# Will this change to a Trainium2 kernel pass its check?

The kernel runs 3 model parts in a row (amd135, samvit, qwen05) on the 8 cores of one Trainium2 chip. It is written with Tile and Bass and kept as a source tree under src/, which a build step joins into one file. The check builds it, runs it in the instruction-level simulator with the race detector on, and compares the outputs with a reference. The source before the change passes.

## The change

~~~diff
--- a/src/amd135/ffn.py
+++ b/src/amd135/ffn.py
@@ -1,9 +1,12 @@
-from src.amd135.config import CHUNKS, EPS, GROUPS
+from src.amd135.config import CHUNKS, EPS, FH, GROUPS
 from src.common import ffn, norm
-from src.common.activate import Gated
+from src.common.env import P
 from src.common.ffn import OTHER, OWN
 from src.common.hidden import Hidden
-ORDER = ((OWN, 0), (OTHER, 0), (OTHER, 1), (OWN, 1))
+from src.common.matmul import HALF
+BLOCKS = FH // P
+PER = HALF // P
+ORDER = [(OWN, b) for b in range(4)] + [(OTHER, b) for b in range(BLOCKS)] + [(OWN, b) for b in range(4, BLOCKS)]
 def run(env, l, talk, xb, window, meanwhile):
     a, pre = env.arena, f"a{l}."
     hT, st = [a[f"{pre}h{i}T"] for i in range(2)], [a[f"{pre}fst{i}"] for i in range(2)]
@@ -18,11 +21,10 @@
     meanwhile()
     env.stream.hold(hT[OTHER][:, 0, :])
     env.stream.open(window)
-    weights = lambda g: [env.stream.get(f"{pre}w_{n}{g}") for n in ("gate", "up")]
-    two = lambda n: [a[f"{pre}{n}{i}"] for i in range(2)]
-    Hidden(env, pre[:-1], ORDER, weights, Gated(env, two("silu"), two("hid"), st), hT, hidT, ((2, 3), (0, 1)), (4, 5)).run()
+    weights = lambda b: [(env.stream.get(f"{pre}w_{n}{b // PER}"), slice(b % PER * P, (b % PER + 1) * P)) for n in ("gate", "up")]
+    Hidden(env, pre[:-1], ORDER, weights, hT, hidT, st).run()
     env.stream.free(*(f"{pre}w_{n}{g}" for g in range(GROUPS) for n in ("gate", "up")))
     down = [env.stream.get(f"{pre}w_down{g}") for g in range(GROUPS)]
-    ffn.finish(env, talk, pre[:-1], xb, hidT, down, (6, 2), last=True)
+    ffn.finish(env, talk, pre[:-1], xb, hidT, st, down, (4, 2), last=True)
     env.stream.free(*(f"{pre}w_down{g}" for g in range(GROUPS)))
 
--- a/src/amd135/plan.py
+++ b/src/amd135/plan.py
@@ -39,8 +39,8 @@
             *(b(f"h{i}T", (P, CHUNKS, P), BF16, (ffn, qkv)[i], ffn) for i in range(2)),
             *(b(f"fst{i}", (P, 16), F32, (ffn, qkv)[i], ffn) for i in range(2)),
             *(b(f"hid{i}T", (P, FH // P, P), BF16, ffn) for i in range(2)),
-            *(b(f"silu{i}", (P, 512), BF16, ffn) for i in range(2)),
-            *(b(f"hid{i}", (P, 512), BF16, ffn) for i in range(2)),
+            *(b(f"bent{i}", (P, P), BF16, ffn) for i in range(2)),
+            *(b(f"{n}{i}", (P, P), F32, ffn) for n in ("gate", "diag", "wide") for i in range(2)),
             b("there", (P, D), F32, ffn),
             b("back", (P, D), F32, qkv, f"a{l + 1}.qkv" if l + 1 < LAYERS else "s.qkv"),
         ]
--- a/src/common/activate.py
+++ b/src/common/activate.py
@@ -1,39 +1,3 @@
-from src.common.env import ACT, ALU
-from src.common.matmul import HALF
 def ready(env, function):
     env.act.activation(env.arena["c.tiny"][:], env.consts.ones[:, :1], function)
-class Gated:
-    def __init__(self, env, silu, hid, scales):
-        self.env, self.silu, self.hid, self.scales = env, silu, hid, scales
-        self.read, self.tiles = [], [*silu, *hid, *scales]
-    def step(self, flow, k, who, g, ps, marks, hid_free):
-        silu, hid, scale = self.silu[k % 2], self.hid[k % 2], self.scales[who][:, 1:2]
-        if k >= 2:
-            flow.wait("act", self.read[k - 2][1])
-        flow.wait("act", marks[0])
-        acted = ("act", flow.mark("act", self.env.act.activation(silu[:], ps[0][:], ACT.Silu, scale=scale)))
-        if hid_free:
-            flow.wait("dve", hid_free)
-        flow.wait("dve", marks[1], acted)
-        mul = self.env.dve.scalar_tensor_tensor(out=hid[:], in0=ps[1][:], scalar=scale, in1=silu[:], op0=ALU.mult, op1=ALU.mult)
-        done = ("dve", flow.mark("dve", mul))
-        self.read.append((acted, done))
-        return done
-class Gelu:
-    def __init__(self, env, pre, hid, bias):
-        self.env, self.pre, self.hid, self.bias = env, pre, hid, bias
-        self.read, self.tiles = [], [*pre, *hid, bias]
-        self.acted = []
-    def step(self, flow, k, who, g, ps, marks, hid_free):
-        pre, hid = self.pre[k % 2], self.hid[k % 2]
-        if k >= 2:
-            flow.wait("dve", self.acted[k - 2])
-        flow.wait("dve", marks[0])
-        add = self.env.dve.tensor_tensor(out=pre[:], in0=ps[0][:], in1=self.bias[:, g * HALF : (g + 1) * HALF], op=ALU.add)
-        self.read.append((("dve", flow.mark("dve", add)),))
-        if hid_free:
-            flow.wait("act", hid_free)
-        flow.wait("act", self.read[k][0])
-        self.acted.append(("act", flow.mark("act", self.env.act.activation(hid[:], pre[:], ACT.Gelu_apprx_tanh))))
-        return self.acted[k]
 
--- a/src/common/ffn.py
+++ b/src/common/ffn.py
@@ -1,18 +1,20 @@
+from src.common.env import ACT, ALU
 from src.common.matmul import project_banks
-from src.common.order import copy_on
 from src.common.routes import WHOLE
 OWN, OTHER = 0, 1
 def share(talk, name, mine, theirs, last=False):
     talk.send(name, lambda r: [(r ^ 1, theirs, mine)], WHOLE, last=last)
     talk.wait(name, WHOLE, [theirs])
-def finish(env, talk, pre, xb, hidT, weights, banks, last):
-    a = env.arena
+def finish(env, talk, pre, xb, hidT, scales, weights, banks, last):
+    a, scale = env.arena, [s[:, 1:2] for s in scales]
     there, back = a[f"{pre}.there"], a[f"{pre}.back"]
     for engine, (cols, ps) in zip(("act", "dve"), project_banks(env, f"{pre}.ps_down", banks[OTHER], hidT[OTHER], weights)):
-        copy_on(env, engine, there[:, cols], ps[:])
+        if engine == "act":
+            env.act.activation(there[:, cols], ps[:], ACT.Copy, scale=scale[OTHER])
+        else:
+            env.dve.tensor_scalar(out=there[:, cols], in0=ps[:], scalar1=scale[OTHER], scalar2=None, op0=ALU.mult)
     share(talk, "y", there[:], back[:], last)
-    out = project_banks(env, f"{pre}.ps_down", banks[OWN], hidT[OWN], weights)
-    for cols, ps in out:
-        env.residual.add(ps[:], cols)
+    for cols, ps in project_banks(env, f"{pre}.ps_down", banks[OWN], hidT[OWN], weights):
+        env.residual.add(ps[:], cols, scale[OWN])
     env.residual.rounded([(slice(None), back)], xb, env.pool)
 
--- a/src/common/hidden.py
+++ b/src/common/hidden.py
@@ -1,59 +1,64 @@
-from src.common.env import BF16, F32, P
-from src.common.matmul import HALF, accumulate
-from src.common.order import alternate
-BLOCKS = HALF // P
+from src.common.env import ACT, ALU, F32, P
+from src.common.ffn import OTHER, OWN
+from src.common.matmul import accumulate
+BANKS = (0, 1, 2, 3, 6)
+LAG = 3
+SPREAD = {3: OWN, 6: OTHER}
 class Hidden:
-    def __init__(self, env, pre, order, weights, activate, hT, hidT, banks, folds):
-        self.env, self.flow, self.order, self.weights, self.activate = env, env.flow, order, weights, activate
-        self.hT, self.hidT = hT, hidT
-        a, n = env.arena, len(weights(0))
-        self.ps = [[a.banks(f"{pre}.psU", b, [P, HALF], F32) for b in pair] for pair in banks]
-        self.psH = [a.banks(f"{pre}.psH", b, [P, BLOCKS, P], BF16) for b in folds]
-        assert all(len(p) == n for p in self.ps)
-        self.products, self.ready, self.folded, self.left = [], [], [], []
+    def __init__(self, env, pre, order, weights, hT, hidT, scales):
+        self.env, self.flow, self.order, self.weights = env, env.flow, order, weights
+        self.hT, self.hidT, self.scales = hT, hidT, scales
+        two = lambda n: [env.arena[f"{pre}.{n}{i}"] for i in range(2)]
+        self.gate, self.bent, self.diag, self.wide = two("gate"), two("bent"), two("diag"), two("wide")
+        self.ps = [env.arena.banks(f"{pre}.psU", b, [P, 2, P], F32) for b in BANKS]
+        self.psS = env.arena.banks(f"{pre}.psS", 7, [P, P], F32)
+        self.products, self.acted, self.done, self.spread = [], [], [], {}
     def run(self):
-        env, tiles = self.env, {}
-        ws = [w for _, g in self.order for w in self.weights(g)]
-        flat = [t for pair in self.ps for t in pair]
+        env, flow, tiles, n = self.env, self.flow, {}, len(self.order)
+        ws = list({id(w): w for _, b in self.order for w, _ in self.weights(b)}.values())
         with env.tc.tile_critical(name="hidden", done=tiles):
-            self.flow.begin()
-            for k in range(len(self.order)):
-                self._step(k)
-            self._fold(len(self.order) - 1)
-            inner = self.activate.tiles
-            shared = [*self.hidT, *self.psH]
-            tiles.update(self.flow.done({"pe": [*self.hT, *ws, *flat, *shared, *inner, env.consts.ident], "act": [*flat, *shared, *inner], "dve": [*flat, *shared, *inner]}))
-    def _step(self, k):
-        who, g = self.order[k]
-        marks = []
-        for i, w in enumerate(self.weights(g)):
-            ps = self.ps[k % 2][i]
-            if k >= 2:
-                self.flow.wait("pe", self.activate.read[k - 2][i])
-            last = accumulate(self.env, ps[:], [(self.hT[who][:, c, :], w[:, c, :]) for c in range(w.shape[1])], last=True)
+            flow.begin()
+            for k in range(n + LAG + 1):
+                if k < n:
+                    self._product(k)
+                if k in SPREAD:
+                    self._spread(SPREAD[k])
+                if 0 <= k - LAG < n:
+                    self._bend(k - LAG)
+                if k > LAG:
+                    self._multiply(k - LAG - 1)
+            inner = [*self.gate, *self.bent, *self.diag, *self.wide, *self.ps, self.psS]
+            pe, dve = [*self.hT, *ws, env.consts.ones, *inner], [env.consts.ident, *self.scales, self.hidT[OWN], *inner]
+            tiles.update(flow.done({"pe": pe, "act": inner, "dve": dve}))
+            last = max(k for k, (who, _) in enumerate(self.order) if who == OTHER)
+            tiles[flow.sems["dve"], self.done[last][1]] = [self.hidT[OTHER][:]]
+    def _product(self, k):
+        who, b = self.order[k]
+        marks, ps = [], self.ps[k % len(BANKS)]
+        if k >= len(BANKS):
+            self.flow.wait("pe", self.done[k - len(BANKS)])
+        for i, (w, cols) in enumerate(self.weights(b)):
+            last = accumulate(self.env, ps[:, i, :], [(w[:, c, cols], self.hT[who][:, c, :]) for c in range(w.shape[1])], last=True)
             marks.append(("pe", self.flow.mark("pe", last)))
-            if i == 0 and k:
-                self._fold(k - 1)
         self.products.append(marks)
-        hid_free = self.folded[k - 2] if k >= 2 else None
-        self.ready.append(self.activate.step(self.flow, k, who, g, self.ps[k % 2], marks, hid_free))
-        if k:
-            self._leave(k - 1)
-    def _fold(self, k):
-        if k >= 2:
-            self.flow.wait("pe", self.left[k - 2])
-        self.flow.wait("pe", self.ready[k])
-        hid, ps = self.activate.hid[k % 2], self.psH[k % 2]
-        for b in range(BLOCKS):
-            last = self.env.pe.transpose(ps[:, b, :], hid[:, b * P : (b + 1) * P], self.env.consts.ident[:])
-        self.folded.append(("pe", self.flow.mark("pe", last)))
-        if k == len(self.order) - 1:
-            self._leave(k)
-    def _leave(self, k):
-        who, g = self.order[k]
-        engine = alternate(k, "act", "dve")
-        self.flow.wait(engine, self.folded[k])
-        out = self.hidT[who][:, g * BLOCKS : (g + 1) * BLOCKS, :]
-        copy = self.env.act.copy if engine == "act" else self.env.dve.tensor_copy
-        self.left.append((engine, self.flow.mark(engine, copy(out, self.psH[k % 2][:]))))
+    def _spread(self, who):
+        env, flow, diag = self.env, self.flow, self.diag[who]
+        scale = self.scales[who][:, 1:2]
+        made = flow.mark("dve", env.dve.tensor_scalar(out=diag[:], in0=env.consts.ident[:], scalar1=scale, scalar2=None, op0=ALU.mult))
+        flow.wait("pe", ("dve", made), *self.spread.values())
+        put = flow.mark("pe", env.pe.matmul(self.psS[:], env.consts.ones[:], diag[:], start=True, stop=True))
+        flow.wait("act", ("pe", put))
+        self.spread[who] = ("act", flow.mark("act", env.act.copy(self.wide[who][:], self.psS[:])))
+    def _bend(self, k):
+        flow, who, gate, bent = self.flow, self.order[k][0], self.gate[k % 2], self.bent[k % 2]
+        flow.wait("dve", self.products[k][0], self.spread[who], *self.acted[k - 2 : k - 1])
+        mul = self.env.dve.tensor_tensor(out=gate[:], in0=self.ps[k % len(BANKS)][:, 0, :], in1=self.wide[who][:], op=ALU.mult)
+        scaled = ("dve", flow.mark("dve", mul))
+        flow.wait("act", scaled, *self.done[k - 2 : k - 1])
+        self.acted.append(("act", flow.mark("act", self.env.act.activation(bent[:], gate[:], ACT.Silu))))
+    def _multiply(self, k):
+        flow, (who, b) = self.flow, self.order[k]
+        flow.wait("dve", self.products[k][1], self.acted[k])
+        mul = self.env.dve.tensor_tensor(out=self.hidT[who][:, b, :], in0=self.ps[k % len(BANKS)][:, 1, :], in1=self.bent[k % 2][:], op=ALU.mult)
+        self.done.append(("dve", flow.mark("dve", mul)))
 
--- a/src/common/residual.py
+++ b/src/common/residual.py
@@ -2,8 +2,9 @@
 class Residual:
     def __init__(self, env, x):
         self.env, self.x, self.due = env, x, None
-    def add(self, term, cols=slice(None)):
-        self.env.dve.tensor_tensor(out=self.x[:, cols], in0=term, in1=self.x[:, cols], op=ALU.add)
+    def add(self, term, cols=slice(None), scale=1.0):
+        x = self.x[:, cols]
+        self.env.dve.scalar_tensor_tensor(out=x, in0=term, scalar=scale, in1=x, op0=ALU.mult, op1=ALU.add)
     def rounded(self, terms, xb, engine):
         x = self.x
         for cols, t in terms:
~~~

## Review

The change alters the PSUM banks and the flow marks that Hidden uses. Which files make up src/, so that the flow class can be opened?

~~~text
$ wc -l src/*
     1 src/NAME
   116 src/amd135/attention.py
    24 src/amd135/config.py
    27 src/amd135/ffn.py
    10 src/amd135/loads.py
    16 src/amd135/merge.py
    47 src/amd135/plan.py
    89 src/amd135/qkv.py
    14 src/amd135/rope.py
    32 src/amd135/setup.py
   206 src/build.py
    38 src/common/activate.py
    56 src/common/arena.py
    28 src/common/chain.py
    28 src/common/columns.py
    31 src/common/consts.py
    21 src/common/env.py
    60 src/common/exchange.py
    17 src/common/ffn.py
    23 src/common/flow.py
    10 src/common/handover.py
    58 src/common/hidden.py
    18 src/common/matmul.py
    26 src/common/norm.py
    10 src/common/order.py
    17 src/common/residual.py
    15 src/common/root.py
    44 src/common/routes.py
    13 src/common/softmax.py
    83 src/common/stream.py
    25 src/common/transpose.py
    17 src/main.py
    83 src/qwen05/attention.py
    17 src/qwen05/config.py
    28 src/qwen05/ffn.py
    20 src/qwen05/inputs.py
    14 src/qwen05/loads.py
    18 src/qwen05/merge.py
    22 src/qwen05/output.py
    44 src/qwen05/plan.py
    36 src/qwen05/qkv.py
    52 src/qwen05/setup.py
    78 src/samvit/attention.py
    10 src/samvit/config.py
    71 src/samvit/early.py
    66 src/samvit/ffn.py
    17 src/samvit/loads.py
    19 src/samvit/merge.py
    55 src/samvit/plan.py
    34 src/samvit/qkv.py
    47 src/samvit/setup.py
   135 src/schedule.py
    28 src/windows.py
  2114 total
~~~

The file list gave src/common/flow.py with 23 lines. How do Flow.begin, wait, mark and done count and order semaphores?

~~~text
$ cat -n src/common/flow.py | sed -n '1,23p'
1	class Flow:
2	    def __init__(self, env, name):
3	        self.env = env
4	        self.engines = {"pe": env.pe, "act": env.act, "dve": env.dve}
5	        self.sems = {n: env.tc.alloc_semaphore(f"{name}_{n}") for n in self.engines}
6	        self.begin()
7	    def begin(self):
8	        self.count = dict.fromkeys(self.engines, 0)
9	        self.seen = {n: dict.fromkeys(self.engines, 0) for n in self.engines}
10	    def mark(self, engine, ins):
11	        ins.then_inc(self.sems[engine], 1)
12	        self.count[engine] += 1
13	        return self.count[engine]
14	    def wait(self, engine, *marks):
15	        for other, count in marks:
16	            if other != engine and count > self.seen[engine][other]:
17	                self.engines[engine].wait_ge(self.sems[other], count)
18	                self.seen[engine][other] = count
19	    def follow(self, engine, ins):
20	        count = self.mark(engine, ins)
21	        self.engines[engine].wait_ge(self.sems[engine], count)
22	    def done(self, tiles):
23	        return {(self.sems[e], self.count[e]): [t[:] for t in ts] for e, ts in tiles.items()}
~~~

Hidden moves to banks 0, 1, 2, 3, 6 and 7. Which other lines take PSUM banks, and where is each flow object created or begun?

~~~text
$ grep -rnE 'banks\(|Flow\(|flow\.begin|project_banks|tile_critical|alloc_semaphore' src
src/qwen05/output.py:18:    ps = a.banks("q.psY", 0, [SEQS, CHUNKS, P], BF16)
src/qwen05/inputs.py:10:    ps = a.banks("q.psN", 1, [P, CHUNKS, MINE], F32)
src/qwen05/setup.py:47:            ps = a.banks("q.psK", 4 + (2 * b + h) % 2, [P, half, P], BF16)
src/qwen05/merge.py:10:    ps = a.banks("q.psO", 0, [P, CHUNKS, MINE], F32)
src/qwen05/attention.py:16:            turned = env.arena.banks("q.psP", 6, [P, BLOCKS // 2, MINE * KV, 32], BF16)
src/qwen05/attention.py:31:    new = a.banks("q.Sn", 4, [P, 1], F32)
src/qwen05/attention.py:38:        s.append(a.banks("q.S", n, [P, PART], F32))
src/qwen05/attention.py:57:    ps = a.banks("q.psPn", 5, [MINE, P], BF16)
src/qwen05/attention.py:67:    o = a.banks("q.O", 5, [P, MINE, G], F32)
src/qwen05/attention.py:81:    ps = a.banks("q.psI", 4, [P, MINE * G], F32)
src/qwen05/ffn.py:11:        ps[n] = a.banks(f"q.ps_{n}", 2 + i, [P, FC, SEQS], F32)
src/qwen05/ffn.py:21:    out = a.banks("q.ps_down", 4, [P, CHUNKS, SEQS], F32)
src/qwen05/qkv.py:10:    ps = a.banks("q.psQ", 2, [P, G + 1, MINE], F32)
src/qwen05/qkv.py:16:    psv = a.banks("q.psV", 3, [MINE, P], F32)
src/qwen05/qkv.py:29:    ps = a.banks("q.psR", 0, [P, G + 1, MINE], F32)
src/samvit/setup.py:41:            ps = a.banks("s.psB", k, [P, 4, P], F32)
src/samvit/merge.py:3:from src.common.matmul import project_banks
src/samvit/merge.py:16:    out = project_banks(env, "s.ps_o", 0, mixT, [env.stream.get("s.w_o")])
src/samvit/early.py:19:        self.psX = env.arena.banks("e.psX", 1, [P, CHUNKS, SEQS], F32)
src/samvit/early.py:34:        ps = env.arena.banks("e.psE", 0, [P, BLOCKS, SEQS], F32)
src/samvit/early.py:48:        ps = env.arena.banks("e.psD", 0, [P, CHUNKS, SEQS], F32)
src/samvit/early.py:60:        sem = self.env.tc.alloc_semaphore(name)
src/samvit/early.py:61:        with self.env.tc.tile_critical(name=name, done={(sem, 1): [t[:] for t in tiles]}):
src/samvit/attention.py:18:        self.s = [[a.banks("s.S", 2 * k + i, [P, 2, P], F32) for i in range(2)] for k in range(2)]
src/samvit/attention.py:19:        self.psP = [a.banks("s.psP", 4 + k, [P, 4, P], BF16) for k in range(2)]
src/samvit/attention.py:20:        self.o = a.banks("s.O", 6, [P, HEADS, E], F32)
src/samvit/ffn.py:28:        w, ps = self.env.stream.get(f"s.w_up{g}"), self.env.arena.banks("s.psU", 6 + k % 2, [P, HALF], F32)
src/samvit/ffn.py:40:        ps = self.env.arena.banks("s.psH", 5, [P, BLOCKS, P], BF16)
src/samvit/ffn.py:47:        ps, hidT = env.arena.banks("s.ps_down", BANKS[i], [P, hi - lo], F32), self.hidT[who]
src/samvit/qkv.py:29:    ps = env.arena.banks(f"s.ps_{n}", bank, [P, D], F32)
src/schedule.py:44:    env.flow = Flow(env, "flow")
src/common/transpose.py:4:    ps = env.arena.banks(name, bank, [P, len(blocks), P], BF16)
src/common/chain.py:24:        with self.env.tc.tile_critical(name=name, done=done):
src/common/chain.py:25:            self.flow.begin()
src/common/arena.py:54:    def banks(self, name, first, shape, dtype):
src/common/flow.py:5:        self.sems = {n: env.tc.alloc_semaphore(f"{name}_{n}") for n in self.engines}
src/common/stream.py:27:        self.sems = [env.tc.alloc_semaphore(f"load{i}") for i in range(DEPTH)]
src/common/stream.py:63:        with env.tc.tile_critical(name=f"load{self.count}", done={(sem, LANDED * len(pieces)): [tile[:]]}):
src/common/stream.py:71:        self.thin = self.thin or [self.env.tc.alloc_semaphore(f"thin{i}") for i in range(2)]
src/common/stream.py:72:        with self.env.tc.tile_critical(name=f"thin_{load.name}", done={(self.thin[i], LANDED * len(range(i, n, 2))): [tile[:]] for i in range(2)}):
(60 lines in all)
~~~

The change uses ones as a matmul operand and reads consts. What shape and type have ones and ident, and what are HALF, P and BANK?

~~~text
$ grep -rnE 'ones|ident|^FH|FH =|FH,|GROUPS|^HALF|HALF =|BANK|^P |P =|P, |\bD, ' src/common
src/common/transpose.py:4:    ps = env.arena.banks(name, bank, [P, len(blocks), P], BF16)
src/common/transpose.py:5:    return ps, [env.pe.transpose(ps[:, i, :], src[:, c * P : (c + 1) * P], env.consts.ident[:]) for i, c in enumerate(blocks)][0]
src/common/arena.py:2:from src.common.env import BANK, BF16
src/common/arena.py:56:        return self.psum.tile(list(shape), dtype, name=f"{name.replace('.', '_')}_{self.count}", offset=first * BANK)
src/common/stream.py:23:    return Load(name, (P, w.shape[0] // P, w.shape[1]), w.rearrange("(c p) n -> p c n", p=P))
src/common/activate.py:4:    env.act.activation(env.arena["c.tiny"][:], env.consts.ones[:, :1], function)
src/common/root.py:5:    return [*(Buf(f"c.{n}", (P, WIDTH), F32, first, last) for n in ("root0", "half")), Buf("c.root1", (P, 1), F32, first, last)]
src/common/root.py:10:    env.pool.tensor_tensor(out=env.arena["c.root1"][:], in0=env.consts.ones[:, :1], in1=one, op=ALU.pow)
src/common/consts.py:10:        b("ident", (P, P), BF16),
src/common/consts.py:11:        b("ones", (P, P), F32),
src/common/consts.py:12:        b("odd", (P, 2), F32, "s.qkv"),
src/common/consts.py:14:        b("tiny", (P, 1), F32),
src/common/consts.py:15:        b("zero", (P, 512), BF16, "a0.qkv"),
src/common/consts.py:20:        self.ident, self.ones, self.odd = (a["c." + n] for n in ("ident", "ones", "odd"))
src/common/consts.py:21:        eye = env.nc.inline_tensor(np.eye(P, dtype=np.float32).astype(mybir.dt.np(BF16)))
src/common/consts.py:22:        env.act.dma_start(out=self.ident[:], in_=eye[:, :])
src/common/consts.py:24:        env.dve.memset(self.ones[:], 1.0)
src/common/columns.py:4:    return [Buf(f"{pre}.rows", (P, P), BF16, loaded, turned), Buf(f"{pre}.cols", (P, P), F32, turned, last)]
src/common/columns.py:18:        ps = env.arena.banks(f"{self.pre}.psC", bank, [P, P], BF16)
src/common/columns.py:19:        first = env.pe.transpose(ps[:, :n], self.rows[:n, :], env.consts.ident[:n, :n])
src/common/env.py:8:P = 128
src/common/env.py:9:BANK = 2048
src/common/matmul.py:2:HALF = 512
src/common/matmul.py:15:        ps = env.arena.banks(name, bank + k, [P, hi - lo], F32)
src/common/exchange.py:5:GROUP = [list(range(CORES))]
src/common/exchange.py:58:        args = dict(replica_groups=GROUP, sems=len(names) + 2, shared_outs=[o[:] for o in outs], alternate_barrier_sems=True)
src/common/hidden.py:10:        self.ps = [[a.banks(f"{pre}.psU", b, [P, HALF], F32) for b in pair] for pair in banks]
src/common/hidden.py:11:        self.psH = [a.banks(f"{pre}.psH", b, [P, BLOCKS, P], BF16) for b in folds]
src/common/hidden.py:25:            tiles.update(self.flow.done({"pe": [*self.hT, *ws, *flat, *shared, *inner, env.consts.ident], "act": [*flat, *shared, *inner], "dve": [*flat, *shared, *inner]}))
src/common/hidden.py:48:            last = self.env.pe.transpose(ps[:, b, :], hid[:, b * P : (b + 1) * P], self.env.consts.ident[:])
~~~

Flow.wait skips same-engine marks, begin resets the counts, and done maps a semaphore and count to tiles. The change adds a second key for dve. The shared Flow semaphores serve several criticals. Which page in docs/ states the rules for done and for waits below the final count?

~~~text
$ grep -rnE 'done=|sem.*clear|clear.*sem|lower count|final count|exact count|highest count' docs
(library or docs, not printed)
~~~

The flow search showed begin in src/common/chain.py at line 25. How do its criticals reuse the same three semaphores, and do their done entries stand at final counts?

~~~text
$ cat -n src/common/chain.py | sed -n '1,28p'
1	class Chain:
2	    ENGINE = {"score": "pe", "lower": "dve", "rise": "act", "turn": "pe", "mix": "pe"}
3	    READS = {"lower": "score", "rise": "lower", "turn": "rise", "leave": "turn", "mix": "leave"}
4	    FREED = {"score": "lower", "lower": "rise", "rise": "turn", "turn": "leave", "leave": "mix"}
5	    def __init__(self, env, units, turns):
6	        self.env, self.flow, self.units, self.turns = env, env.flow, units, turns
7	        self.marks = {s: {} for s in (*self.ENGINE, "leave")}
8	    def engine(self, stage, u):
9	        return self.ENGINE.get(stage) or self.leaver(u)
10	    def leaver(self, u):
11	        raise NotImplementedError
12	    def go(self, stage, u, *more):
13	        if not 0 <= u < self.units:
14	            return
15	        e, need = self.engine(stage, u), list(more)
16	        if stage in self.READS:
17	            need.append(self.marks[self.READS[stage]][u])
18	        if stage in self.FREED and u >= self.turns[stage]:
19	            need.append(self.marks[self.FREED[stage]][u - self.turns[stage]])
20	        self.flow.wait(e, *need)
21	        self.marks[stage][u] = (e, self.flow.mark(e, getattr(self, stage)(u)))
22	    def section(self, name, order, tiles):
23	        done = {}
24	        with self.env.tc.tile_critical(name=name, done=done):
25	            self.flow.begin()
26	            order()
27	            for (engine, count), some in tiles():
28	                done.setdefault((self.flow.sems[engine], count), []).extend(t[:] for t in some)
~~~

The chain section lists many counts on one semaphore; the docs search pointed to 02-tile.md in docs/trainium-docs/programming-models, lines 118 to 173. What do those lines require of lists, shared semaphores and tiles finished before the end?

~~~text
$ cat -n docs/trainium-docs/programming-models/02-tile.md | sed -n '116,176p'
(library or docs, not printed)
~~~

The tile page showed that the values in done= count from the section's entry and that listed tiles are to be finished at their value. Where do docs/ state what the simulator does when two engines collide in one PSUM bank?

~~~text
$ grep -rnE 'PSUM_COLLISION|[Cc]ollision|bank × quadrant' docs/trainium-docs/memories
(library or docs, not printed)
~~~

bend waits for products[k][0], while the up group of the same block goes to the same bank. Which lines in lib/ detect a PE write and another engine's access to one PSUM bank?

~~~text
$ grep -rnE '[Cc]ollision|COLLISION|same.bank|psum_bank|bank.*race|race.*bank' lib/concourse
(library or docs, not printed)
~~~

The search pointed to lib/concourse/race_detector.pyi line 48, and 02-psum.md line 206 says that unordered accesses of two engines to the same quadrant of one bank raise a conflict. Does the detector decide by order or by simulated time?

~~~text
$ cat -n lib/concourse/race_detector.pyi | sed -n '1,80p'
(library or docs, not printed)
~~~

The docs search pointed to docs/trainium-docs/memories/02-psum.md lines 183 to 206 on bank collisions. Do those lines make the gate and up halves of one psU bank, read by DVE and written by PE, a conflict when only the gate group is waited for?

~~~text
$ cat -n docs/trainium-docs/memories/02-psum.md | sed -n '164,210p'
(library or docs, not printed)
~~~

The detector text decides by order and counts reads, with bytes irrelevant, so bend's wait for products[k][0] leaves the up group open. Beside the bank question, the Copy activation with a tile as scale in finish could be refused. Does src/ already use activation with Copy or a tile as scale?

~~~text
$ grep -rnE 'ACT\.Copy|ACT\.Identity|scale=|scalar_tensor_tensor' src
src/qwen05/attention.py:14:        env.act.activation(env.arena["q.probs"][:, cols], s[n][:], ACT.Exp, scale=SCALE, bias=least, accum_out=sums[:, n : n + 1])
src/qwen05/attention.py:19:            env.act.activation(sums[:, 4:5], new[:], ACT.Exp, scale=SCALE, bias=least)
src/qwen05/qkv.py:35:    env.dve.scalar_tensor_tensor(out=out, in0=qk[:, :G, :], scalar=cos, in1=t[:, :G, :], op0=ALU.mult, op1=ALU.add)
src/qwen05/qkv.py:36:    env.dve.scalar_tensor_tensor(out=a["q.kn"][:], in0=qk[:, G, :], scalar=cos, in1=t[:, G, :], op0=ALU.mult, op1=ALU.add)
src/common/transpose.py:21:        env.act.activation(dst[:, c, :], ps[0][:, i, :], ACT.Identity, scale=gain(c), bias=bias(c) if bias else 0.0)
src/common/norm.py:9:        env.act.activation(junk[:, lo:hi], xb[:, lo:hi], ACT.Square, scale=xb.shape[1] ** -0.5, accum_out=stats[:, 2 + i : 3 + i])
src/common/norm.py:22:    env.dve.scalar_tensor_tensor(out=st[:, 15:16], in0=st[:, 0:1], scalar=-1.0, in1=st[:, 14:15], op0=ALU.mult, op1=ALU.mult)
src/common/norm.py:24:    env.act.activation(xn[:, half:], x[:, half:], ACT.Identity, scale=st[:, 14:15], bias=st[:, 15:16])
src/common/activate.py:14:        acted = ("act", flow.mark("act", self.env.act.activation(silu[:], ps[0][:], ACT.Silu, scale=scale)))
src/common/activate.py:18:        mul = self.env.dve.scalar_tensor_tensor(out=hid[:], in0=ps[1][:], scalar=scale, in1=silu[:], op0=ALU.mult, op1=ALU.mult)
src/common/softmax.py:4:        out=low, in0=ps, in1=bias, scale=-scale, scalar=3.0e38, op0=ALU.add, op1=ALU.min, accum_out=least
src/common/softmax.py:7:    return env.act.activation(probs, low, ACT.Exp, scale=-1.0, bias=least, accum_out=sums)
src/amd135/qkv.py:59:            env.act.activation(self.rows[i][:, m], self.ps[n, i][:], ACT.Copy, scale=self.st[i][:, 1:2])
src/amd135/qkv.py:67:            self.env.act.activation(out, src[:, :, h], ACT.Copy, scale=self.st[i][:, 1:2])
~~~

The last lines showed that src/amd135/qkv.py line 59 already uses Copy with a tile as scale. The outstanding question is whether the gate read of a shared psU bank, ordered behind the gate group, is reported against the up group.

## Verdict

1. The change puts gate and up of one block in one psU tile of [P, 2, P] F32: 2*128*4 = 1024 bytes, inside one 2048-byte bank. The old src/common/hidden.py line 10 gave each its own bank.
2. Reuse of a psU bank is closed: _product waits for done[k-5]. gate and bent reuse waits for acted[k-2] and done[k-2]. psS reuse waits for the earlier spread.
3. Deadlock in the body: block k-5 is multiplied at step k-1, and diag for OTHER stands after multiply 1, while product 6 needs done[1]. No cycle appears.
4. Semaphores: the values listed in done= count from the section's entry, and Chain.section lists several values on one semaphore; the early hidT[OTHER] entry names its last writer.
5. Copy with a tile scale already stands in src/amd135/qkv.py line 59. ones and diag are F32.
6. Heaviest risk: _bend(k) waits for products[k][0], the gate mark, then DVE reads the bank into which PE writes up. The spreads are put after products 3 and 6, so they cover blocks 0 to 6. For block 7, the latest PE mark that DVE has waited for is products[7][0], that of the gate group, behind the put after product 6. Nothing orders the up group of block 7 with that read. The detector counts bank and quadrant, whatever the bytes, so it likely raises PsumBankConflict.

Forecast: data race.

## The check

~~~text
tile_stack_amd135_samvit_qwen05.py: 51 modules, 1934 lines
E   concourse.bass_interp.WorkerRaceCondition: Worker process crashed during simulation: 5 (exit code 1), 6 (exit code 1), 8 (exit code 1)
E   Worker 5 raised bass_rust.PsumBankConflict: PSUM bank conflict (core 4): DVE READ(a0_psU_40_3071) and the earlier PE WRITE(a0_psU_40_3071) both use PSUM bank 2, partitions 0-31, and nothing orders them: the earlier instruction is PE instruction #542 and engine DVE is only synchronized with PE instructions through #536. Two engines may not access one 2048-byte PSUM bank within the same 32-partition quadrant at the same time, reads included and whether or not their bytes overlap (here partitions 0-127 on PE and 0-127 on DVE): the bank is one single-ported RAM per partition and the hardware does not arbitrate. On trn2 the NEFF runs to completion and NRT reports TRAINIUM_NC_ERROR_TYPE_PSUM_COLLISION (NRT_EXEC_COMPLETED_WITH_ERR, code 1004), a colliding read can return corrupted data and a colliding Activation or DVE write is mostly dropped; measured for every pairing of a PE write, an Activation read or write and a DVE read or write in one block, clean across quadrants and across banks. Order the two with a semaphore wait, or put them on different banks. (neuron-cc's scheduler fences
E   Prior Instruction I-3209 :  PE Matmult out=[dt.float32@a0_psU_40_3071_set+128:[[256, 128], [1, 128]]] in=[dt.bfloat16@a0_h1T_567_set+640:[[768, 128], [1, 128]], dt.bfloat16@a0_w_up0_1862_set+2944:[[3072, 128], [1, 128]]] start_tensor_calc=False stop_tensor_calc=True tile_size=(128, 128) tile_position=(0, 0)  update:S[flow_pe]++1 layer=timed_kernel
E   Current Instruction I-3269 : DVE TensorTensor wait:S[flow_pe]>=49 out=[dt.float32@a0_gate1_3062_set:[[128, 128], [1, 128]]] in=[dt.float32@a0_psU_40_3071_set:[[256, 128], [1, 128]], dt.float32@a0_wide1_3068_set:[[128, 128], [1, 128]]] op=AluOpType.mult  update:S[flow_dve]++1 layer=timed_kernel
E   Prior WRITE AP: PhysicalAccessPattern(ap=[[256, 128], [1, 128]], offset=128, dtype=dt.float32, dynamic_ap_info=None, memref='a0_psU_40_3071', memsetref='a0_psU_40_3071_set', shape_register=None, bass_ap=None)
E   Current READ AP: PhysicalAccessPattern(ap=[[256, 128], [1, 128]], offset=0, dtype=dt.float32, dynamic_ap_info=None, memref='a0_psU_40_3071', memsetref='a0_psU_40_3071_set', shape_register=None, bass_ap=None)
E   Prior Instruction Traceback:
E     File "test_sim_stack_amd135_samvit_qwen05.py", line 1161, in test_tile_stack_amd135_samvit_qwen05
E       _rtest()
E     File "test_sim_stack_amd135_samvit_qwen05.py", line 867, in test_tile_stack_amd135_samvit_qwen05
E       _ret = tile_stack_amd135_samvit_qwen05_kernel(tc, ins, outs)
E     File "src/main.py:17, in tile_stack_amd135_samvit_qwen05_kernel
E       schedule__run(env)
E     File "src/schedule.py:63, in schedule__run
E       schedule__amd_layer(env, 0, amd[0], a["a1.xb"], schedule__first_extras)
E     File "src/schedule.py:95, in schedule__amd_layer
E       amd135_ffn__run(env, l, talk, out, window["hidden"], lambda: extras(env, "hidden"))
E     File "src/amd135/ffn.py:25, in amd135_ffn__run
E       common_hidden__Hidden(env, pre[:-1], amd135_ffn__ORDER, weights, hT, hidT, st).run()
E     File "src/common/hidden.py:23, in run
E       self._product(k)
E     File "src/common/hidden.py:41, in _product
E       last = common_matmul__accumulate(self.env, ps[:, i, :], [(w[:, c, cols], self.hT[who][:, c, :]) for c in range(w.shape[1])], last=True)
E     File "src/common/matmul.py:5, in common_matmul__accumulate
E       return [env.pe.matmul(out, l, r, start=i == 0, stop=i == len(pairs) - 1) for i, (l, r) in enumerate(pairs)][-1 if last else 0]
E   Current Instruction Traceback:
E     File "test_sim_stack_amd135_samvit_qwen05.py", line 1161, in test_tile_stack_amd135_samvit_qwen05
E       _rtest()
E     File "test_sim_stack_amd135_samvit_qwen05.py", line 867, in test_tile_stack_amd135_samvit_qwen05
E       _ret = tile_stack_amd135_samvit_qwen05_kernel(tc, ins, outs)
E     File "src/main.py:17, in tile_stack_amd135_samvit_qwen05_kernel
E       schedule__run(env)
E     File "src/schedule.py:63, in schedule__run
E       schedule__amd_layer(env, 0, amd[0], a["a1.xb"], schedule__first_extras)
E     File "src/schedule.py:95, in schedule__amd_layer
E       amd135_ffn__run(env, l, talk, out, window["hidden"], lambda: extras(env, "hidden"))
E     File "src/amd135/ffn.py:25, in amd135_ffn__run
E       common_hidden__Hidden(env, pre[:-1], amd135_ffn__ORDER, weights, hT, hidT, st).run()
E     File "src/common/hidden.py:27, in run
E       self._bend(k - common_hidden__LAG)
E     File "src/common/hidden.py:55, in _bend
E       mul = self.env.dve.tensor_tensor(out=gate[:], in0=self.ps[k % len(common_hidden__BANKS)][:, 0, :], in1=self.wide[who][:], op=common_env__ALU.mult)
E   (The other workers' errors are in this exception's `raised`, and on stderr.)
1 failed
~~~

## Finding the cause

The check answered the question of the bank: PsumBankConflict on core 4, DVE against PE in PSUM bank 2, with the prior write on h1T and up columns 384 to 511 of group 0, which is block 7 of ORDER. Does waiting for the up mark in _bend order every such read, and does the rest of the changed kernel then pass?

The message names DVE's multiply in _bend (src/common/hidden.py line 55) reading a psU tile in bank 2 against a PE matmul of _product (line 41) at offset 128, the up half. The matmul reads a0_h1T and a0_w_up0 at 2944 = 5*512 + 384, so it is OTHER block 3, entry 4 + 3 = 7 of ORDER. _bend waits for products[7][0], the mark of the gate group; DVE is synchronized through PE instruction 536, and the write is 542, the last of the six up matmuls behind it. The change put both groups in one [P, 2, P] tile, inside one bank, where the old code had a bank for each. The gate mark therefore no longer frees the bank from PE.

~~~diff
--- a/src/common/hidden.py
+++ b/src/common/hidden.py
@@ -51,7 +51,7 @@
         self.spread[who] = ("act", flow.mark("act", env.act.copy(self.wide[who][:], self.psS[:])))
     def _bend(self, k):
         flow, who, gate, bent = self.flow, self.order[k][0], self.gate[k % 2], self.bent[k % 2]
-        flow.wait("dve", self.products[k][0], self.spread[who], *self.acted[k - 2 : k - 1])
+        flow.wait("dve", self.products[k][1], self.spread[who], *self.acted[k - 2 : k - 1])
         mul = self.env.dve.tensor_tensor(out=gate[:], in0=self.ps[k % len(BANKS)][:, 0, :], in1=self.wide[who][:], op=ALU.mult)
         scaled = ("dve", flow.mark("dve", mul))
         flow.wait("act", scaled, *self.done[k - 2 : k - 1])
~~~

The bank conflict between _bend and the up group should disappear, since the up mark follows both groups of the block on PE. No new cycle is expected, because product k needs done[k-5]. The kernel likely passes; SBUF placement and accuracy were not computed.

~~~text
tile_stack_amd135_samvit_qwen05.py: 51 modules, 1934 lines
Relative error of output 0 in the simulator: 6.333e-03
Relative error of output 1 in the simulator: 7.973e-03
Relative error of output 2 in the simulator: 8.547e-03
1 passed
~~~

## Why

In src/common/hidden.py the change puts the gate and up products of a block in the two halves of one psU tile, inside one PSUM bank. For block 7, _bend let DVE read the gate half after products[7][0], the gate group's mark on flow_pe, while nothing ordered the six up matmuls behind it with the read. The check reported PsumBankConflict on core 4 in bank 2: DVE was synchronized with PE through instruction 536, and the write was 542. Waiting for products[k][1] instead, the only edit, gave a pass, which isolates this wait as the cause. In these versions, a wait for the gate mark before reading gate held where gate and up had separate banks and failed for block 7 where they shared one, while a wait for the up mark held in the shared bank.

Read before the verdict: src/common/flow.py:1-23, src/common/chain.py:1-28, docs/trainium-docs/programming-models/02-tile.md:116-176, lib/concourse/race_detector.pyi:1-80, docs/trainium-docs/memories/02-psum.md:164-210.
